# Will this change to a Trainium2 kernel pass its check?

The kernel runs 3 model parts in a row (gemma, jetmoe, whisper) on the 8 cores of one Trainium2 chip. It is written with Tile and Bass and kept as a source tree under src/, which a build step joins into one file. The check builds it, runs it in the instruction-level simulator with the race detector on, and compares the outputs with a reference. The source before the change passes.

## The change

~~~diff
--- a/src/common/plan.py
+++ b/src/common/plan.py
@@ -130,6 +130,7 @@
         "self_pT": 6,
         "self_mix": 5,
         "memT": (0, 1),
+        "kv_first": (4, 6),
         "kv": (2, 3, 4),
         "kv_last": (6, 7),
         "columns": (5, 6),
--- a/src/jetmoe/down.py
+++ b/src/jetmoe/down.py
@@ -103,7 +103,7 @@
     b = k.bank
     loads, queue = k.stream.listed(beside)
     done = loads | {
-        (p.rows[3], 2): [k.y_send[LAST], k.yw, k.const.ident, b[6], b[7]],
+        (p.rows[3], 2): [k.y_send[LAST], k.yw, k.const.ident, b[6], b[7], k.warm.zeros],
         (p.full[3], 1): [k.hid, *piece_slots(k, FIRST, len(DOWN))],
         (p.cut[2], 1): [b[4]],
         (p.cut[3], 1): [b[5]],
--- a/src/schedule.py
+++ b/src/schedule.py
@@ -16,7 +16,7 @@
 from src.jetmoe.plan import add_slots, place_gates, place_last_bank, place_ring
 from src.jetmoe.route import load_slots_in_use
 from src.whisper.config import D as D_WHISPER
-from src.whisper.loads import load_first, load_third, second_loads
+from src.whisper.loads import load_first, second_loads
 from src.whisper.order import (
     background, before_x, first_norm, first_residual, mix, mlp_half as whisper_mlp, queries, scores, second_residual,
     self_attention, spread_vectors,
@@ -96,7 +96,6 @@
         sum_batch(j, i, dummies=8 if i == 0 else 0)
         hand_on(j, i)
     last_rows(j, second_loads(w))
-    load_third(w)
     place_middle(w)
     open_exchange(w)
     collect_first(j)
--- a/src/whisper/cross_kv.py
+++ b/src/whisper/cross_kv.py
@@ -8,7 +8,8 @@
         pt = k.map.bank("memT", [P, 5, P], BF16, turn=half)
         k.last = turn(k.nc, k.const.ident, [(pt[:, a, :], k.mem[f][:, 5 * half + a :: NK]) for a in range(5)])
         dst = k.memT[:, 5 * half : 5 * half + 5, ts(f, P)]
-        return lambda: copy(k.nc, (DVE, ACT)[half], dst, pt[:])
+        engine = (DVE, ACT)[half] if f else ACT
+        return lambda: copy(k.nc, engine, dst, pt[:])
     return unit
 def k_heads(k, f, n, bank):
     cell = {}
@@ -60,7 +61,7 @@
 def reads(name, pending):
     return pending[0] == "T" and name[0] != "T" and pending[1] == name[1]
 def kv_units(k):
-    k.kv_banks, turns = "kv", count()
+    k.kv_banks, turns = "kv_first", count()
     def bank(shape):
         return k.map.bank(k.kv_banks, shape, turn=next(turns))
     units = vector_units(k, bank)
--- a/src/whisper/layer_norm.py
+++ b/src/whisper/layer_norm.py
@@ -7,7 +7,7 @@
     nc, tile = k.nc, k.map.tile
     st = tile("keep", "ln1_st", [T, 3, 6], F32)
     for n, (lo, hi) in enumerate(CHUNKS):
-        nc.vector.bn_stats(out=st[:, n, :], in_=k.x[:, lo:hi])
+        k.x_here = nc.vector.bn_stats(out=st[:, n, :], in_=k.x[:, lo:hi])
     mv = tile("keep", "ln1_mv", [T, 2], F32)
     nc.vector.bn_aggr(out=mv[:], in_=st[:])
     rstd = tile("keep", "ln1_rstd", [T, 1], F32)
--- a/src/whisper/loads.py
+++ b/src/whisper/loads.py
@@ -17,12 +17,12 @@
     k.stream.section("whisper_first", [*vectors(k), *w_qkv])
 def second_loads(k):
     return [mem(k, 0), *halves(k.w_ck, by_partition(k.ins["w_ck"]))]
-def load_third(k):
+def load_third(k, after):
     wo = k.ins["w_o"][:, :].rearrange("(i r) c -> r i c", r=320)
     mid = k.ins["w_o"][:, :].rearrange("(i r) c -> i r c", r=320)[:, 128:192].rearrange("i (s q) c -> i s (q c)", q=2)
     full = Load([k.w_oO], [(k.w_oO[:, 0::2], wo[0:128]), (k.w_oO[:, 1::2], wo[192:320])])
     middle = Load([k.w_oC], [(k.w_oC[:].rearrange("p q c -> p (q c)"), mid)])
-    k.stream.section("whisper_third", [mem(k, 1), mem(k, 2), full, middle, mem(k, 3)], window=[(3, 3)])
+    k.stream.section("whisper_third", [mem(k, 1), mem(k, 2), full, middle, mem(k, 3)], after=after, window=[(3, 3)])
 def middle_loads(k):
     w_cq, up_bias = whole(k.w_cq, by_partition(k.ins["w_cq"])), whole(k.b_up, as_row(k.ins["b_up"]))
     groups = [mem(k, 4), w_cq, mem(k, 5), up_bias], halves(k.w_cv, by_partition(k.ins["w_cv"]))
--- a/src/whisper/order.py
+++ b/src/whisper/order.py
@@ -8,7 +8,7 @@
 )
 from src.whisper.cross_kv import kv_units, reads, swap_k, swap_v
 from src.whisper.layer_norm import ln1_normalize, ln1_transpose
-from src.whisper.loads import late_loads, middle_loads
+from src.whisper.loads import late_loads, load_third, middle_loads
 from src.whisper.mlp import (
     down, exchange_partials, final_residual, fold_up, fold_up_columns, gather_output, mlp, reduce_columns, store,
 )
@@ -30,9 +30,14 @@
     k.late = late_loads(k)
     k.middle = middle_loads(k)
 def first_norm(k, meanwhile):
+    k.bg.run("k_bias T00 T01")
+    k.bg.settle()
     ln1_normalize(k)
-    k.bg.run("T00 T01")
-    k.warm(3, 4)
+    load_third(k, k.x_here)
+    k.bg.run("K00 K01")
+    k.bg.settle()
+    k.kv_banks = "kv"
+    k.warm(2, 5)
     ln1_transpose(k)
     out = residual_columns(k)
     project_qkv(k, 0)
@@ -48,7 +53,7 @@
     self_scores(k, 0)
     self_scores(k, 1)
     evacuate_v(k)
-    run("k_bias K00a K01a")
+    run("T10 T11")
     k.warm(2, 0)
     self_softmax(k, 0)
     self_softmax(k, 1)
@@ -56,40 +61,42 @@
     k.warm(1, 0)
     self_mix_o(k)
     gather_mix_o(k)
-    run("K00b")
+    k.bg.settle()
+    run("K10a")
     self_transposes_c(k)
-    run("T10")
+    run("T20")
     self_scores(k, 2)
-    run("T11")
+    run("T21")
     self_softmax(k, 2)
-    run("K01b T20")
+    run("K10b K11")
+    k.stream.behind(k.middle[0], k.last)
     self_mix_transpose(k, (2,))
     k.warm(1, 4)
     self_mix_c(k)
     gather_mix_c(k)
     row_tables(k)
     clear_middle_head(k)
-    run("K10 K11 T21")
-    k.stream.behind(k.middle[0], k.last)
+    run("K20 K21 T30")
 def first_residual(k):
     run = k.bg.run
-    run("M0 own K20")
+    run("T31 M0 own")
+    k.bg.settle()
     k.res1 = residual(k, "residual", k.xb, 4, 0, "res1")
-    o_projection(k, lambda: run("K21 T30"), lambda: run("T31"))
+    o_projection(k, lambda: run("K30 T40"), lambda: run("T41"))
     k.stream.behind(k.middle[1], k.sums_sent)
 def queries(k):
     bg = k.bg
-    bg.run("norms K30")
-    bg.run("T40 K31")
+    bg.run("norms K31")
+    bg.loads += k.late
+    bg.run("T50 K40")
     fold_cq(k)
-    bg.loads += k.late
-    bg.run("T41 M2")
+    bg.run("T51 M2")
     spread_cq(k)
-    bg.run("K40")
+    bg.run("K41")
     swap_k(k, 0, 4)
-    bg.run("T50 T51 K41")
+    bg.run("K50")
     cross_q(k)
-    bg.run("K50 K51 M4 v_bias", load=False)
+    bg.run("K51 M4 v_bias", load=False)
     swap_cq(k)
     cross_q_tiles(k)
     bg.settle()
~~~

## Review

The diff adds a bank entry kv_first on banks 4 and 6 in src/common/plan.py and points kv_units at it. Which other names of the bank table use banks 4 and 6?

~~~text
$ cat -n src/common/plan.py | sed -n '95,174p'
95	        "row_x": 7,
96	        "row_z": 0,
97	        "sum_y": 0,
98	        "sum_x": 6,
99	        "sum_z": 0,
100	        "x1T": 0,
101	        "r2": 6,
102	        "w_gate": (4, 2),
103	        "w_up": (5, 3),
104	        "w_gate_section": (0, 2, 4),
105	        "w_up_section": (1, 3, 5),
106	        "y2": (6, 7),
107	    },
108	    "jetmoe": {
109	        "route": 5,
110	        "weigh": 4,
111	        "all": tuple(range(N_BANKS)),
112	        "x_turned": (6, 0),
113	        "shared": (0, 0, 6, 0),
114	        "shared_turned": (6, 7),
115	        "shared_rows": (6, 7),
116	        "gathered": (1, 2, 3, 4, 5, 7),
117	        "dense": (1, 2, 3, 6),
118	        "cut": ({"vector": 0, "scalar": 1}, {"vector": 2, "scalar": 3}, {"vector": 4}, {"scalar": 5}),
119	        "turned": ((6, 7), (0, 1), (6, 7), (6, 7)),
120	        "sums": ({"vector": 0, "scalar": 1}, {"vector": 2, "scalar": 3}, {"vector": 2}, {"scalar": 3}),
121	    },
122	    "whisper": {
123	        "hT": (7, 5),
124	        "x_own": 4,
125	        "qk": 6,
126	        "v": 7,
127	        "qkT": 5,
128	        "qkcT": 7,
129	        "self_scores": (6, 5, 7),
130	        "self_pT": 6,
131	        "self_mix": 5,
132	        "memT": (0, 1),
133	        "kv": (2, 3, 4),
134	        "kv_last": (6, 7),
135	        "columns": (5, 6),
136	        "gram": 7,
137	        "cq_rows": 0,
138	        "cq_gb": 5,
139	        "cq": 7,
140	        "cqT": 7,
141	        "cqcT": 5,
142	        "cross_scores": (0, 3),
143	        "cross_pT": (0, 1, 3, 4),
144	        "norm": 0,
145	        "cross_mix": (2, 5),
146	        "up_rows": (0, 1),
147	        "upgb": 4,
148	        "x2T": 7,
149	        "up": (0, 1, 2, 3, 4),
150	        "spread3": 6,
151	        "down": (7, 5, 0),
152	        "reduce": 4,
153	    },
154	}
~~~

Lines 108-153 show that kv_first's banks 4 and 6 are also x_own and qk in whisper, and that jetmoe turns and cuts use banks 4, 6 and 7. The order.py hunks move K00, K01 and load_third into first_norm. In what order do first_norm and before_x emit work, and what settles the banks before x_own and qk?

~~~text
$ cat -n src/whisper/order.py | sed -n '1,80p'
1	from src.common.order import Background, look_back
2	from src.common.spread import feature_columns
3	from src.whisper.columns import co_projection, o_projection, residual
4	from src.whisper.config import CW, NK, T
5	from src.whisper.cross_attn import (
6	    cross_mix, cross_norm, cross_out, cross_q, cross_q_tiles, cross_qc_tile, cross_scores, cross_softmax,
7	    cross_spread, cross_transpose, fold_cq, spread_cq, swap_cq,
8	)
9	from src.whisper.cross_kv import kv_units, reads, swap_k, swap_v
10	from src.whisper.layer_norm import ln1_normalize, ln1_transpose
11	from src.whisper.loads import late_loads, middle_loads
12	from src.whisper.mlp import (
13	    down, exchange_partials, final_residual, fold_up, fold_up_columns, gather_output, mlp, reduce_columns, store,
14	)
15	from src.whisper.prologue import clear_middle_head, constants, core_registers, qkv_bias, residual_columns, row_tables
16	from src.whisper.self_attn import (
17	    evacuate_qk, evacuate_v, gather_mix_c, gather_mix_o, project_qkv, self_mix_c, self_mix_o, self_mix_transpose,
18	    self_scores, self_softmax, self_transposes, self_transposes_c, swap_c,
19	)
20	def before_x(k):
21	    k.nc.scalar.preload_act_table_set("natural_log_exp_and_others")
22	    constants(k)
23	    core_registers(k)
24	def spread_vectors(k, banks):
25	    a, b = (bank[:] for bank in banks)
26	    feature_columns(k, k.rowsA, k.lnA, a[:, 0 : 2 * NK].rearrange("p (a n) -> p a n", n=2))()
27	    qkv_bias(k, b[0:T, 0 : 3 * CW].rearrange("t (n c) -> t n c", n=3))
28	def background(k):
29	    k.bg = Background(k, kv_units(k), reads)
30	    k.late = late_loads(k)
31	    k.middle = middle_loads(k)
32	def first_norm(k, meanwhile):
33	    ln1_normalize(k)
34	    k.bg.run("T00 T01")
35	    k.warm(3, 4)
36	    ln1_transpose(k)
37	    out = residual_columns(k)
38	    project_qkv(k, 0)
39	    project_qkv(k, 1)
40	    out()
41	    evacuate_qk(k)
42	    swap_c(k)
43	    project_qkv(k, 2)
44	    meanwhile()
45	def self_attention(k):
46	    run = k.bg.run
47	    self_transposes(k)
48	    self_scores(k, 0)
49	    self_scores(k, 1)
50	    evacuate_v(k)
51	    run("k_bias K00a K01a")
52	    k.warm(2, 0)
53	    self_softmax(k, 0)
54	    self_softmax(k, 1)
55	    self_mix_transpose(k, (0, 1))
56	    k.warm(1, 0)
57	    self_mix_o(k)
58	    gather_mix_o(k)
59	    run("K00b")
60	    self_transposes_c(k)
61	    run("T10")
62	    self_scores(k, 2)
63	    run("T11")
64	    self_softmax(k, 2)
65	    run("K01b T20")
66	    self_mix_transpose(k, (2,))
67	    k.warm(1, 4)
68	    self_mix_c(k)
69	    gather_mix_c(k)
70	    row_tables(k)
71	    clear_middle_head(k)
72	    run("K10 K11 T21")
73	    k.stream.behind(k.middle[0], k.last)
74	def first_residual(k):
75	    run = k.bg.run
76	    run("M0 own K20")
77	    k.res1 = residual(k, "residual", k.xb, 4, 0, "res1")
78	    o_projection(k, lambda: run("K21 T30"), lambda: run("T31"))
79	    k.stream.behind(k.middle[1], k.sums_sent)
80	def queries(k):
~~~

The bank table shows no release rule for the banks, so that rule is still open. The schedule.py hunk removes load_third(w) before place_middle(w). Which jetmoe calls come before and after first_norm, and when does the background list start?

~~~text
$ cat -n src/schedule.py | sed -n '62,135p'
62	    shared_tile(j, 0)
63	    gather(j, 2)
64	    turn_half(j, 2, 0)
65	    shared_tile(j, 1)
66	    turn_half(j, 2, 1)
67	    end_gemma(g)
68	def jetmoe(g, j, w):
69	    store_gemma(g, range(NT - 1))
70	    look_back(g.nc, [g.out_all[NT - 1]])
71	    add_slots(j, RING)
72	    load_ring(j, EARLY, RING)
73	    store_gemma(g, [NT - 1])
74	    last_tiles(j)
75	    g.map.free("rows")
76	    j.map.free("hidden")
77	    fall_back(j)
78	    j.map.free("keep", "temp")
79	    place_x(w)
80	    gate_projection(j, w.x_landing)
81	    load_ring(j, RING, None)
82	    up_projection(j)
83	def jetmoe_to_whisper(j, w):
84	    def hand_on(k, i):
85	        cols = batch_columns(i)
86	        n = min(cols.stop, D_WHISPER) - cols.start
87	        if n > 0:
88	            to_everyone(k.ex, w.x_landing, slice(cols.start, cols.start + n), k.near[i][0:OWN:TB, 0, 0:n])
89	    rows(j)
90	    place_first(w)
91	    load_first(w)
92	    w.warm = Warm(w, j.warm.zeros)
93	    before_x(w)
94	    spread_vectors(w, [j.bank[b] for b in j.map.banks("turned")[0]])
95	    for i in range(LAST):
96	        sum_batch(j, i, dummies=8 if i == 0 else 0)
97	        hand_on(j, i)
98	    last_rows(j, second_loads(w))
99	    load_third(w)
100	    place_middle(w)
101	    open_exchange(w)
102	    collect_first(j)
103	    background(w)
104	def whisper(j, w):
105	    place_small(w)
106	    first_norm(w, lambda: last_sums(j))
107	    end(j)
108	    place_late(w)
109	    self_attention(w)
110	    first_residual(w)
111	    store(j, 0)
112	    queries(w)
113	    settle(j)
114	    scores(w)
115	    store(j, 1)
116	    store(j, 2)
117	    mix(w)
118	    second_residual(w)
119	    whisper_mlp(w)
120	def run_program(g, j, w):
121	    gemma(g, j)
122	    gemma_to_jetmoe(g, j)
123	    jetmoe(g, j, w)
124	    jetmoe_to_whisper(j, w)
125	    whisper(j, w)
~~~

Line 106 gives last_sums as meanwhile, and background follows collect_first at lines 102-103; line 92 hands j.warm.zeros to w.warm. The down.py hunk adds k.warm.zeros to a done list. Which work uses banks 4 to 7 last?

~~~text
$ cat -n src/jetmoe/down.py | sed -n '60,139p'
60	        nc.tensor.wait_ge(p.rows[g - 1], 2)
61	    elif g == 1:
62	        nc.tensor.wait_ge(p.cut[0], len(CUT_BANKS[0]))
63	    for u, b in enumerate(TURN_BANKS[g]):
64	        tb = k.bank[b][:].bitcast(BF16)
65	        for a in range(n):
66	            mm = nc.tensor.transpose(tb[:, ts(a, P)], k.yw[:, first + a, u].rearrange("p s r -> p (s r)"), ident[:])
67	            p.signal(mm, *[p.turned[g]] * (a == n - 1))
68	def copy_rows(k, p, g, name):
69	    u, width = ("vector", "scalar").index(name), GROUPS[g][1] * P
70	    i, at = in_batch(g)
71	    src, dst = k.bank[TURN_BANKS[g][u]][:].bitcast(BF16)[:, 0:width], k.y_send[i][:, u, at : at + width]
72	    step(getattr(k.nc, name), [(p.turned[g], u + 1)], lambda: copy(k.nc, (DVE, ACT)[u], dst, src), p.rows[g])
73	FIRST = COMPLETE[1] + 1
74	SHARED_BEHIND = {n: n - 1 for n in range(1, TB + 1)}
75	TURN_BEHIND = COMPLETE[0] + 2
76	def piece_slots(k, first, end):
77	    return k.ring.holding(2 * N_PIECES + first, 2 * N_PIECES + end)
78	def down_section(k, p):
79	    b = k.bank
80	    done = {
81	        (p.sent, TB): [k.s_send, k.hs_all, k.wsd],
82	        (p.rows[0], 2): [k.y_send[0], b[6], b[7]],
83	        (p.rows[1], 2): [k.y_send[1], b[0], b[1], b[2], b[3], k.yw, k.const.ident],
84	        (p.full[1], 1): [b[4], b[5], k.hid, *piece_slots(k, 0, FIRST)],
85	    }
86	    with critical(k, "down", done):
87	        for n in range(FIRST):
88	            down_pieces(k, p, [n])
89	            if n in SHARED_BEHIND:
90	                see_hidden(k, p, N_BANKS)
91	                shared_down_products(k, p, SHARED_BEHIND[n])
92	            if n == TURN_BEHIND:
93	                turn_windows(k, p, 0)
94	        turn_windows(k, p, 1)
95	        take_shared_rows(k, p)
96	        for name in ("vector", "scalar"):
97	            for g in (0, 1):
98	                cut_windows(k, p, g, name)
99	            for g in (0, 1):
100	                copy_rows(k, p, g, name)
101	        k.nc.gpsimd.wait_ge(p.freed, SEND_BEHIND)
102	def last_rows_section(k, p, beside):
103	    b = k.bank
104	    loads, queue = k.stream.listed(beside)
105	    done = loads | {
106	        (p.rows[3], 2): [k.y_send[LAST], k.yw, k.const.ident, b[6], b[7]],
107	        (p.full[3], 1): [k.hid, *piece_slots(k, FIRST, len(DOWN))],
108	        (p.cut[2], 1): [b[4]],
109	        (p.cut[3], 1): [b[5]],
110	    }
111	    with critical(k, "last_rows", done):
112	        down_pieces(k, p, range(FIRST, len(DOWN)))
113	        k.nc.sync.wait_ge(p.freed, 2 * N_PIECES + FIRST + 1)
114	        k.stream.issue(queue, ())
115	        k.warm(4, TURN_BANKS[2][0])
116	        for g in (2, 3):
117	            turn_windows(k, p, g)
118	        for name in ("vector", "scalar"):
119	            for g in (2, 3):
120	                cut_windows(k, p, g, name)
121	            for g in (2, 3):
122	                copy_rows(k, p, g, name)
~~~

Nothing printed so far shows when a bank of kv_units is taken, so that part of the order is open. The cross_kv.py hunks change the T copy engine and the initial bank name. When do k_bias, T and K units take their banks, how many parts has each, and which engine empties each?

~~~text
$ cat -n src/whisper/cross_kv.py | sed -n '1,80p'
1	from itertools import count
2	from src.common.matmul import accumulate, affine, copy, turn
3	from src.common.types import ACT, ALU, BF16, DVE, P, ts
4	from src.whisper.config import HF, NF, NK
5	from src.whisper.prologue import vector_units
6	def transpose(k, f, half):
7	    def unit():
8	        pt = k.map.bank("memT", [P, 5, P], BF16, turn=half)
9	        k.last = turn(k.nc, k.const.ident, [(pt[:, a, :], k.mem[f][:, 5 * half + a :: NK]) for a in range(5)])
10	        dst = k.memT[:, 5 * half : 5 * half + 5, ts(f, P)]
11	        return lambda: copy(k.nc, (DVE, ACT)[half], dst, pt[:])
12	    return unit
13	def k_heads(k, f, n, bank):
14	    cell = {}
15	    dst, bias = k.kn[:, HF * n + 128 * f : HF * n + 128 * f + 128], k.b_ckf[:, n : n + 1]
16	    cols = slice(192 * n, 192 * n + 128)
17	    def multiply(half):
18	        pairs = [(k.w_ck[half][:, a, cols], k.memT[:, 5 * half + a, ts(f, P)]) for a in range(5)]
19	        k.last = accumulate(k.nc, cell["ps"][:], pairs, first=half == 0, last=half == 1)
20	    def first():
21	        cell["ps"] = bank([P, P])
22	        multiply(0)
23	    def second():
24	        multiply(1)
25	        ps = cell["ps"]
26	        if n == 0:
27	            return lambda: k.nc.vector.tensor_scalar(out=dst, in0=ps[:], scalar1=bias, scalar2=None, op0=ALU.add)
28	        return lambda: affine(k.nc, ACT, dst, ps[:], 1.0, bias)
29	    def whole():
30	        first()
31	        return second()
32	    return first, second, whole
33	def k_middle(k, f, bank):
34	    def unit():
35	        ps = bank([P, P])
36	        for a in range(NK):
37	            for b in range(2):
38	                k.nc.tensor.matmul(
39	                    ps[64 * b : 64 * b + 64, :], lhsT=k.w_ck[a // 5][:, a % 5, 128:192],
40	                    rhs=k.memT[:, a, ts(f + b, P)], start=a == 0, stop=a == NK - 1,
41	                )
42	        def out():
43	            for b in range(2):
44	                half = slice(64 * b, 64 * b + 64)
45	                affine(k.nc, ACT, k.kco[0:64, ts(f + b, P)], ps[half, :], 1.0, k.b_ckf[half, 2:3])
46	        return out
47	    return unit
48	def v_frames(k, f, bank):
49	    cell = {}
50	    def pairs(half):
51	        return [(k.memT[:, 5 * half + a, ts(f, P)], k.w_cv[half][:, a, :]) for a in range(5)]
52	    def first():
53	        cell["ps"] = bank([P, 320])
54	        k.last = accumulate(k.nc, cell["ps"][:], pairs(0), last=False)
55	    def second():
56	        ps = cell["ps"]
57	        k.last = accumulate(k.nc, ps[:], pairs(1), first=False)
58	        return lambda: k.nc.vector.tensor_tensor(out=k.vn[:, f, :], in0=ps[:], in1=k.b_cvb[:], op=ALU.add)
59	    return first, second
60	def reads(name, pending):
61	    return pending[0] == "T" and name[0] != "T" and pending[1] == name[1]
62	def kv_units(k):
63	    k.kv_banks, turns = "kv", count()
64	    def bank(shape):
65	        return k.map.bank(k.kv_banks, shape, turn=next(turns))
66	    units = vector_units(k, bank)
67	    for f in range(NF):
68	        v = v_frames(k, f, bank)
69	        for n in range(2):
70	            units[f"T{f}{n}"] = transpose(k, f, n)
71	            for part, unit in zip(("a", "b", ""), k_heads(k, f, n, bank)):
72	                units[f"K{f}{n}{part}"] = unit
73	            units[f"V{f}{n}"] = v[n]
74	        if f % 2 == 0:
75	            units[f"M{f}"] = k_middle(k, f, bank)
76	    return units
77	def swap_k(k, lo, hi):
78	    at = slice(128 * lo, 128 * hi)
79	    def moves(par):
80	        other = (1 - par) * HF
~~~

Lines 64-76 take a bank when a unit runs, so k_bias, K00 and K01 take banks 4, 6 and 4 if k_bias takes one. Where are bg.run, bg.settle, stream.section and Warm defined, and which lines use warm.zeros, x_here, kv_banks and load_third?

~~~text
$ grep -rnE 'def section|def behind|def listed|def issue|class |def settle|def run\b|def run\(|def critical|def bank\(|\.zeros|x_here|kv_banks|load_third|def vector_units|def last_sums|def collect_first|def look_back|def end\(' src
src/jetmoe/order.py:105:def collect_first(k):
src/jetmoe/order.py:108:def last_sums(k):
src/jetmoe/order.py:111:def end(k):
src/jetmoe/order.py:113:def settle(k):
src/jetmoe/routed.py:9:class Pipeline:
src/jetmoe/routed.py:25:class Projection:
src/jetmoe/routed.py:29:    def run(self, order, before=()):
src/whisper/cross_kv.py:63:    k.kv_banks, turns = "kv", count()
src/whisper/cross_kv.py:64:    def bank(shape):
src/whisper/cross_kv.py:65:        return k.map.bank(k.kv_banks, shape, turn=next(turns))
src/whisper/prologue.py:51:def vector_units(k, bank):
src/whisper/order.py:97:    k.kv_banks = "kv_last"
src/whisper/loads.py:20:def load_third(k):
src/schedule.py:19:from src.whisper.loads import load_first, load_third, second_loads
src/schedule.py:92:    w.warm = Warm(w, j.warm.zeros)
src/schedule.py:99:    load_third(w)
src/gemma/order_mlp.py:84:def end(k):
src/common/registers.py:7:class CoreIndex:
src/common/arena.py:10:class Arena:
src/common/arena.py:33:    def bank(self, layer, bank, shape, dtype, name):
src/common/arena.py:37:class Space:
src/common/arena.py:49:    def bank(self, what, shape, dtype=F32, turn=0):
src/common/spread.py:20:class SplitSpread:
src/common/stream.py:7:class Load:
src/common/stream.py:22:class Stream:
src/common/stream.py:35:    def section(self, name, loads, after=None, window=()):
src/common/stream.py:43:    def listed(self, loads):
src/common/stream.py:52:    def issue(self, queue, window):
src/common/stream.py:66:    def behind(self, pieces, earlier):
src/common/order.py:3:def run(steps, count=None):
src/common/order.py:17:def look_back(nc, tiles):
src/common/order.py:24:class Warm:
src/common/order.py:26:        self.k, self.zeros = k, zeros
src/common/order.py:29:        out, zeros = self.place(bank), self.zeros
src/common/order.py:32:class Background:
src/common/order.py:37:    def run(self, names, load=True):
src/common/order.py:45:    def settle(self):
src/common/constants.py:2:class Constants:
src/common/steps.py:2:def critical(k, name, done):
src/common/steps.py:12:    def behind(*waits):
(57 lines in all)
~~~

The grep puts Stream in src/common/stream.py, Warm and Background in src/common/order.py, and critical in src/common/steps.py. load_third now passes after=k.x_here to Stream.section. What does after wait for, what does window gate, and how does listed release the loaded tiles to the done list?

~~~text
$ cat -n src/common/stream.py | sed -n '1,80p'
1	from dataclasses import dataclass
2	from src.common.order import start_after
3	from src.common.steps import critical
4	from src.common.types import P
5	N_SEMS = 24
6	@dataclass
7	class Load:
8	    tiles: list
9	    pieces: list
10	def by_partition(ap):
11	    rest = " ".join("abc"[: len(ap.shape) - 1])
12	    return ap.rearrange(f"(p k) {rest} -> p k {rest}", p=P)
13	def by_tile(ap):
14	    rest = " ".join("abc"[: len(ap.shape) - 1])
15	    return ap.rearrange(f"(t p) {rest} -> p t {rest}", p=P)
16	def as_row(ap):
17	    return ap.rearrange("(o n) -> o n", o=1)
18	def in_steps(tile, src, step):
19	    return Load([tile], [(tile[:, i : i + step], src[:, i : i + step]) for i in range(0, tile.shape[1], step)])
20	def whole(tile, src):
21	    return Load([tile], [(tile[:], src)])
22	class Stream:
23	    def __init__(self, tc, sems):
24	        self.tc, self.nc, self.sems = tc, tc.nc, sems
25	        self.turns = sems.many("load", N_SEMS)
26	        self.began = sems.one("stream_began")
27	        self.turn = 0
28	    def _listed(self, load, counts, done):
29	        for dst, src in load.pieces:
30	            sem = self.turns[self.turn % N_SEMS]
31	            self.turn += 1
32	            counts[sem] = counts.get(sem, 0) + 16
33	            done.setdefault((sem, counts[sem]), []).extend(load.tiles)
34	            yield sem, counts[sem], dst, src
35	    def section(self, name, loads, after=None, window=()):
36	        done, queue = self.listed(loads)
37	        with critical(self, name, done) as section:
38	            if after is not None:
39	                start_after(self.tc, section, after)
40	            if (self.began, 1) in done:
41	                self.nc.sync.nop().then_inc(self.began, 1)
42	            self.issue(queue, window)
43	    def listed(self, loads):
44	        counts, done, queue = {}, {}, []
45	        for load in loads:
46	            if isinstance(load, Load):
47	                queue.extend(self._listed(load, counts, done))
48	            else:
49	                done.setdefault((self.began, 1), []).extend(load.listed())
50	                queue.append(load)
51	        return done, queue
52	    def issue(self, queue, window):
53	        sync, landed = self.nc.sync, []
54	        for item in queue:
55	            if not isinstance(item, tuple):
56	                item.load(sync)
57	                continue
58	            sem, value, dst, src = item
59	            in_flight = [n for first, n in window if len(landed) >= max(first, n)]
60	            if in_flight:
61	                sync.wait_ge(*landed[-in_flight[-1]])
62	            if len(landed) >= N_SEMS:
63	                sync.wait_ge(*landed[-N_SEMS])
64	            sync.dma_start(out=dst, in_=src).then_inc(sem, 16)
65	            landed.append((sem, value))
66	    def behind(self, pieces, earlier):
67	        for n, (dst, src) in enumerate(pieces):
68	            load = self.nc.sync.dma_start(out=dst, in_=src)
69	            if n == 0:
70	                start_after(self.tc, load.ins, earlier)
71	    def aside(self, engine, pieces):
72	        for dst, src in pieces:
73	            engine.dma_start(out=dst, in_=src)
~~~

The grep names Warm at line 24 and Background at line 32 of src/common/order.py, and k.bg.settle is called anew in first_norm. When does a background unit emit its copy, what does settle flush, and which memory does Warm write and read?

~~~text
$ cat -n src/common/order.py | sed -n '1,62p'
1	from concourse import mybir
2	from src.common.types import P
3	def run(steps, count=None):
4	    while count is None or count > 0:
5	        try:
6	            next(steps)
7	        except StopIteration:
8	            return
9	        if count is not None:
10	            count -= 1
11	def start_after(tc, what, earlier, reason="keep bulk loads out of the exchange's way"):
12	    data = mybir.DependencyInfo(mybir.DependencyClass.Sync, mybir.DependencyReason.DATA)
13	    tc.add_manual_dep(what, earlier.ins.name, data, reason=reason)
14	def ignore(tc, later, earlier, reason):
15	    for one in earlier:
16	        tc.declare_no_dep(later.ins, one.ins, reason=reason)
17	def look_back(nc, tiles):
18	    nc.sync.keepalive_nop([nc.sync.lower_ap(tile[:]) for tile in tiles])
19	WIDTH = 512
20	def make_zeros(k, region):
21	    zeros = k.map.tile(region, "zeros", [P, WIDTH])
22	    k.nc.vector.memset(zeros[:], 0.0)
23	    return zeros
24	class Warm:
25	    def __init__(self, k, zeros, place=None):
26	        self.k, self.zeros = k, zeros
27	        self.place = place or (lambda bank: k.map.bank(bank, [P, WIDTH]))
28	    def __call__(self, count, bank):
29	        out, zeros = self.place(bank), self.zeros
30	        for _ in range(count):
31	            self.k.nc.tensor.matmul(out[:], zeros[:, 0:P], zeros[:], start=True, stop=True)
32	class Background:
33	    def __init__(self, k, units, needs):
34	        self.k, self.units, self.needs = k, units, needs
35	        self.evacuate, self.pending = None, ""
36	        self.loads = []
37	    def run(self, names, load=True):
38	        for name in names.split():
39	            assert not self.pending or not self.needs(name, self.pending), (name, self.pending)
40	            after = self.units.pop(name)()
41	            self.settle()
42	            self.evacuate, self.pending = after, name
43	            if self.loads and load:
44	                self.k.stream.behind([self.loads.pop(0)], self.k.last)
45	    def settle(self):
46	        if self.evacuate:
47	            self.evacuate()
48	        self.evacuate, self.pending = None, ""
~~~

The grep listed last_sums and collect_first in src/jetmoe/order.py without their bodies. The K copies now come before the last_sums that first_norm receives. Starting at src/jetmoe/order.py, which banks do the last sums take?

~~~text
$ cat -n src/jetmoe/order.py | sed -n '78,120p'
78	    for b in range(last):
79	        shared_turn(k, b, k.hs[b])
80	    keep_own_rows(k)
81	def fall_back(k):
82	    with k.tc.If(k.overflows > 0, label="dense"):
83	        dense(k)
84	def gate_projection(k, *hand_over):
85	    place_experts(k)
86	    k.p = Pipeline(k)
87	    open_exchange(k, *hand_over)
88	    gate_section(k, k.p)
89	def up_projection(k):
90	    arrivals = shared_gather(k)
91	    place_routed(k)
92	    up_section(k, k.p)
93	    for arrival in arrivals:
94	        arrival.wait()
95	    place_send(k)
96	def rows(k):
97	    down_section(k, k.p)
98	    k.map.free("sg", "hs_all")
99	    shared_rows_exchange(k)
100	    k.arrivals = [send_rows(k, i) for i in range(LAST)]
101	def last_rows(k, beside):
102	    last_rows_section(k, k.p, beside)
103	    k.map.free(*(f"slot{i}" for i in range(RING)), "routed")
104	    k.arrivals.append(send_rows(k, LAST))
105	def collect_first(k):
106	    for i in range(LAST):
107	        collect(k, i)
108	def last_sums(k):
109	    sum_batch(k, LAST)
110	    collect(k, LAST)
111	def end(k):
112	    k.map.free("rows", "early", "arrive")
113	def settle(k):
114	    k.ex.settle()
115	    k.ex.settle_root()
~~~

Lines 105-110 give last_sums as sum_batch(LAST) then collect, without banks, so that stays open. Hazards: banks 4 and 6 against last_sums, x_own and qk; zeros after the last_rows release; tiles K00, K01 or load_third need before place_late; sync blocked behind x_here. Where are kn, b_ckf, w_oO, mem and sum_batch set?

~~~text
$ grep -rnE 'def place_(first|middle|small|late)|"kn"|k\.b_ckf.*=|"b_ckf"|"w_oO"|"memT",|def mem\(|"mem|def sum_batch|def place_x|"k_bias"|tile_critical|done\.items|make_zeros|"zeros"|place_bank|\.warm = |after=|freed_by|"ln1_st"' src
src/jetmoe/order.py:1:from src.common.order import Warm, make_zeros
src/jetmoe/order.py:27:    k.warm = Warm(k, make_zeros(k, "zeros"), lambda bank: k.bank[bank])
src/jetmoe/routed.py:84:    freed_by_act = {(0, PER_BANK * b): lambda b=b: wait(p.gated, b + 1) for b in range(N_BANKS)}
src/jetmoe/routed.py:88:        Projection(k, p, 1).run(other_rows(0), freed_by_act)
src/jetmoe/loads.py:17:def load_ring(k, first, end, window=None, after=None):
src/jetmoe/loads.py:18:    k.stream.section(f"ring{first}", [k.ring.feed(first, k.pieces[first:end], window)], after=after)
src/jetmoe/combine.py:51:def sum_batch(k, i, dummies=0):
src/whisper/cross_kv.py:8:        pt = k.map.bank("memT", [P, 5, P], BF16, turn=half)
src/whisper/config.py:15:    spec = {"mem": ("hbm", None)}
src/whisper/plan.py:4:def place_x(k):
src/whisper/plan.py:7:def place_first(k):
src/whisper/plan.py:15:    k.mem = [m.tile("load2", f"mem{f}", [P, D]) for f in range(4)]
src/whisper/plan.py:17:    k.w_oO = m.tile("load3", "w_oO", [P, N_CORES, CW])
src/whisper/plan.py:29:    k.b_ckf = m.tile("keep", "b_ckf", [P, 3], F32)
src/whisper/plan.py:37:def place_middle(k):
src/whisper/plan.py:39:    k.mem += [m.tile("w_mid", f"mem{f}", [P, D]) for f in (4, 5)]
src/whisper/plan.py:48:    k.memT = m.tile("memT", "memT", [P, NK, HF])
src/whisper/plan.py:49:    k.kn = m.tile("kv", "kn", [P, 2 * HF])
src/whisper/plan.py:52:def place_small(k):
src/whisper/plan.py:65:def place_late(k):
src/whisper/loads.py:13:def mem(k, f):
src/whisper/loads.py:14:    return whole(k.mem[f], by_tile(k.ins["mem"])[:, f])
src/whisper/layer_norm.py:8:    st = tile("keep", "ln1_st", [T, 3, 6], F32)
src/schedule.py:25:def early_pieces(j, end, after=None):
src/schedule.py:28:    load_ring(j, first, end, window=2, after=after)
src/schedule.py:92:    w.warm = Warm(w, j.warm.zeros)
src/gemma/order_attention.py:1:from src.common.order import Warm, make_zeros, run
src/gemma/order_attention.py:22:    k.warm = Warm(k, make_zeros(k, "w2"))
src/gemma/loads.py:45:    k.stream.section(f"gemma_gate_up{g}", [main_rows(k, name, g, 8) for name in ("w_gate", "w_up")], after=after)
src/common/stream.py:35:    def section(self, name, loads, after=None, window=()):
src/common/order.py:20:def make_zeros(k, region):
src/common/order.py:21:    zeros = k.map.tile(region, "zeros", [P, WIDTH])
src/common/plan.py:44:    "zeros": (_GEMMA["wr"][0] + 8192, 1024),
src/common/plan.py:71:    "memT": _on("slot9", 0, 16384),
src/common/plan.py:132:        "memT": (0, 1),
src/common/steps.py:3:    return k.tc.tile_critical(name=name, done={key: [as_ap(tile) for tile in tiles] for key, tiles in done.items()})
~~~

The grep puts memT and kn in place_middle (src/whisper/plan.py:48-49) and b_ckf at line 29, ahead of first_norm, so none of these three waits on place_late. It puts sum_batch at src/jetmoe/combine.py:51. Which banks and engines does sum_batch take for the last batch?

~~~text
$ cat -n src/jetmoe/combine.py | sed -n '1,80p'
1	from src.common.exchange import dealt
2	from src.common.handover import store_on_root
3	from src.common.matmul import copy, product, turn_out
4	from src.common.types import ACT, ALU, BF16, DVE, F32, P, SP, ts
5	from src.jetmoe.config import BATCHES, CAP, E, GROUPS, IN_SBUF, OWN, QOWN, SUM_BANKS, TB, WIN, batch_columns, in_batch
6	def owned_mask(k):
7	    k.mask_own = k.map.tile("route", "mask_own", [OWN, E], BF16)
8	    k.nc.vector.tensor_scalar(k.mask_own[:], k.gates_own[:], 0.0, None, ALU.not_equal)
9	def owned_products(k):
10	    for i, (lhsT, rhs) in enumerate(((k.own_before[:], k.total[:]), (k.lower[0:OWN, 0:OWN], k.mask_own[:]))):
11	        product(k.nc, k.route_ps[0:OWN, 32 + i * E : 32 + (i + 1) * E], lhsT, rhs)
12	def owned_positions(k):
13	    k.own_pos = k.map.tile("route", "own_pos", [OWN, 2, E], F32)
14	    copy(k.nc, DVE, k.own_pos[:].rearrange("m a e -> m (a e)"), k.route_ps[0:OWN, 32 : 32 + 2 * E])
15	def weigh_rows(k):
16	    nc, tile = k.nc, k.map.tile
17	    ext, loc, r1, weight = (tile("route", name, [OWN, E], F32) for name in ("ext", "loc", "r1", "weight"))
18	    nc.vector.tensor_scalar(ext[:], k.own_pos[:, 0, :], float(CAP - WIN), 0.0, ALU.subtract, ALU.max)
19	    nc.vector.tensor_tensor(loc[:], k.own_pos[:, 1, :], ext[:], ALU.add)
20	    nc.vector.scalar_tensor_tensor(r1[:], loc[:], 1.0, k.mask_own[:], ALU.add, ALU.mult)
21	    copy(nc, DVE, weight[:], k.gates_own[:])
22	    k.q = tile("route", "q", [OWN, 2, E, 16], BF16)
23	    index = k.iota1[0:OWN, 0:WIN].rearrange("p (u r) -> p u r", u=2)
24	    for e in range(E):
25	        nc.vector.tensor_scalar(
26	            k.q[:, :, e, :], index, r1[:, e : e + 1], weight[:, e : e + 1], ALU.is_equal, ALU.mult
27	        )
28	def weigh_turn(k):
29	    turn_out(k, "weigh", ACT, k.weigh[:], [k.q[:, u].rearrange("p e r -> p (e r)") for u in range(2)])
30	def send_rows(k, i):
31	    return k.ex.everyone(k.y_recv[i][:], k.y_send[i][:], tracked=i == 0, **dealt(2))
32	def sum_places(k, g):
33	    width, (_, at) = GROUPS[g][1] * P // len(SUM_BANKS[g]), in_batch(g)
34	    for n, (name, b) in enumerate(SUM_BANKS[g].items()):
35	        yield slice(at + n * width, at + (n + 1) * width), k.bank[b][0:OWN, 0:width], name
36	def start_sums(k, g):
37	    at = batch_columns(in_batch(g)[0]).start
38	    for cols, ob, _ in sum_places(k, g):
39	        sx = k.sx[:, at + cols.start : at + cols.stop]
40	        k.nc.tensor.matmul(ob, k.pair[:], sx, start=True, stop=False, skip_group_check=True)
41	def finish_sums(k, g):
42	    rows = k.y_recv[in_batch(g)[0]]
43	    for cols, ob, _ in sum_places(k, g):
44	        for u in range(2):
45	            k.nc.tensor.matmul(
46	                ob, k.weigh[:, u, :], rows[:, u, cols], start=False, stop=u == 1, skip_group_check=True
47	            )
48	def copy_sums(k, g):
49	    for cols, ob, name in sum_places(k, g):
50	        copy(k.nc, DVE if name == "vector" else ACT, k.near[in_batch(g)[0]][0:OWN, 0, cols], ob)
51	def sum_batch(k, i, dummies=0):
52	    for g in BATCHES[i]:
53	        start_sums(k, g)
54	    k.warm(dummies, k.map.banks("turned")[0][0])
55	    k.arrivals[i].wait()
56	    for g in BATCHES[i]:
57	        finish_sums(k, g)
58	        copy_sums(k, g)
59	def collect(k, i):
60	    near, far = k.near[i], k.far[i]
61	    def place(rank):
62	        if rank < IN_SBUF[i]:
63	            return near[ts(rank % 2, OWN), rank // 2, :]
64	        return far[0][ts(rank - IN_SBUF[i], OWN), :]
65	    landing = [near[:], *(rows[:, :] for rows in far)]
66	    k.ex.root(place, near[0:OWN, 0, :], landing)
67	def store(k, i):
68	    cols, n = batch_columns(i), IN_SBUF[i] * QOWN
69	    out = k.out[:, cols].rearrange("(b q) f -> b q f", b=TB)
70	    near = [(out[b, 0:n, :].rearrange("(a q) f -> q a f", q=2 * QOWN), k.near[i][b:P:TB, :, :]) for b in range(TB)]
71	    far = [(out[:, n:P, :], rows[:, :].rearrange("(q b) f -> b q f", b=TB)) for rows in k.far[i]]
72	    store_on_root(k, {SP: near + far})
~~~

Lines 51-58 take their banks from SUM_BANKS, likely the plan's sums: banks 2 and 3 for groups 2 and 3, apart from 4 and 6. Following vector_units (src/whisper/prologue.py:51) and clear_middle_head, now behind middle loads: which tiles does k_bias read and write, does its unit take a bank, and what does the clear overwrite?

~~~text
$ cat -n src/whisper/prologue.py | sed -n '14,93p'
14	        setattr(k, name, value)
15	def constants(k):
16	    nc = k.nc
17	    nc.gpsimd.memset(k.mask[:], 0.0)
18	    select(nc, k.mask[:], ALU.is_ge, MASKED, 0, 1, -1)
19	    nc.vector.memset(k.second[:, 0:1], 0.0)
20	    nc.vector.memset(k.second[:, 1:2], 1.0)
21	    nc.vector.memset(k.eps[:], EPS)
22	    for t in (k.QA, k.QB, k.QC):
23	        nc.vector.memset(t[:], 0.0)
24	    with nc.allow_low_precision("sums of one 1 and zeros"):
25	        by_row = k.const.ident[:].rearrange("p (r s) -> p s r", s=16)
26	        nc.vector.tensor_reduce(out=k.every16[:], in_=by_row, axis=AX, op=ALU.add)
27	def clear_middle_head(k):
28	    for t in (k.kco, k.kcr):
29	        k.nc.gpsimd.memset(t[64:128, :], 0.0)
30	def row_tables(k):
31	    nc = k.nc
32	    nc.gpsimd.memset(k.sel[:], 1.0)
33	    nc.gpsimd.memset(k.tok[:], 0.0)
34	    nc.gpsimd.memset(k.tokC[:], 0.0)
35	    for j, n in enumerate((NA, NB)):
36	        select(nc, k.sel[:, j, 0:64], ALU.is_ge, 0.0, n - 1, -1, 0)
37	        select(nc, k.sel[:, j, 64:128], ALU.is_ge, 0.0, -n, 1, 0)
38	        cols = k.tok[:, j, 0:NA] if j == 0 else k.tok[:, j, NA:T]
39	        select(nc, cols, ALU.not_equal, 1.0, 0, 1, -1)
40	        select(nc, cols, ALU.not_equal, 1.0, -n, 1, -1)
41	    select(nc, k.tokC[:], ALU.not_equal, 1.0, -2 * NB, 1, -1)
42	def qkv_bias(k, ps):
43	    spread_row(k, ps, k.b_qkv[:])
44	    copy(k.nc, ACT, k.b_qkvb[:], ps)
45	def own_columns(k, m):
46	    return bass.ds(k.col0 + m, CW // 2, 2)
47	def residual_columns(k):
48	    pt = k.map.bank("x_own", [80, 2, T], BF16)
49	    turn(k.nc, k.const.ident, [(pt[:, m, :], k.x[:, own_columns(k, m)]) for m in range(2)])
50	    return lambda: copy(k.nc, DVE, k.xb[:], pt[:])
51	def vector_units(k, bank):
52	    nc = k.nc
53	    def k_bias():
54	        ps = bank([P, 3])
55	        for n in range(2):
56	            gather_columns(k, ps[:, n : n + 1], k.b_ck[:, 192 * n : 192 * n + 128])
57	        for lo in (0, 64):
58	            gather_columns(k, ps[lo : lo + 64, 2:3], k.b_ck[:, 128:192])
59	        return lambda: copy(nc, DVE, k.b_ckf[:], ps[:])
60	    def norms():
61	        return feature_columns(k, k.rowsB, k.lnB, bank([P, NK, 4]))
62	    def own():
63	        ps = bank([80, 2, 7])
64	        for m in range(2):
65	            product(nc, ps[:, m, 0:4], k.rowsB[:, own_columns(k, m)], k.const.ident[:4, :4])
66	            gather_columns(k, ps[:, m, 4:7], k.rowsO[:, m::2])
67	        return lambda: copy(nc, DVE, k.own[:], ps[:])
68	    def v_bias():
69	        ps = bank([P, 320])
70	        spread_row(k, ps[:], k.b_cv[:])
71	        return lambda: copy(nc, ACT, k.b_cvb[:], ps[:])
72	    return dict(k_bias=k_bias, norms=norms, own=own, v_bias=v_bias)
~~~

The last lines answer: k_bias takes a bank, reads b_ck, writes b_ckf on DVE, and the clear writes rows 64 to 127 of kco and kcr. Turns 0, 1, 2 therefore give k_bias, K00, K01 banks 4, 6, 4. Still open: kv memory, late loads before fold_cq, zeros in done. Does the changed kernel pass?

## Verdict

1. The change runs k_bias, T00, T01, K00 and K01 in first_norm, before last_sums (src/schedule.py:106), and delays load_third until the last bn_stats over x (k.x_here).
2. Banks: last_sums uses the SUM_BANKS banks (src/jetmoe/combine.py:32-58). These are likely the sums of src/common/plan.py:120, banks 2 and 3 for groups 2 and 3. The old kv banks 2, 3, 4 would have met them. The turns at src/whisper/cross_kv.py:63-65 with kv_first give k_bias 4, K00 6, K01 4. Banks 4 and 6 stand in the done list of last_rows (src/jetmoe/down.py:106-108). settle emits the K01 copy before x_own (4) and qk (6). K10a, turn 3, takes bank 2 after last_sums.
3. Background order: settle before K00 and K10a meets the assertion at src/common/order.py:39; before K30 the pending unit would be own, which the assertion lets pass.
4. Placement: memT, kn and b_ckf are placed before first_norm (src/whisper/plan.py:29-49).
5. load_third: section restarts its counts but the turn order is unchanged, because place_middle, open_exchange, collect_first and background likely open no section. x comes from hand_on, emitted earlier, so a cycle through sync is unlikely.
6. Late loads: six units of queries still pop them, T50 to K50. Their placement was not read: open.
7. Zeros: its release follows PE order through turned and rows[3]; later users of its memory were not read: open. The kv region is also open.
8. The bank collision weighs most and does not fire, so a pass is likely.

Forecast: passes.

## The check

~~~text
tile_stack_gemma_jetmoe_whisper_b.py: 50 modules, 3287 lines
Relative error of output 0 in the simulator: 7.878e-03
Relative error of output 1 in the simulator: 8.922e-03
Relative error of output 2 in the simulator: 1.004e-02
1 passed
~~~

## What the pass rests on

The changed kernel passed with the relative errors of all three outputs near 1e-2, but the run does not show why. The earlier grep showed Arena.bank and Space.bank in src/common/arena.py. How does Arena.bank make the tile of a bank, and does it hand over from a bank tile that is still to be used, such as those of last_sums?

~~~text
$ cat -n src/common/arena.py | sed -n '1,75p'
1	from src.common.plan import BANKS, BANK_BYTES, N_BANKS, PLAN, SBUF_BYTES
2	from src.common.types import BF16, F32, I32
3	_BYTES = {BF16: 2, F32: 4, I32: 4}
4	_ALIGN = 32
5	def bytes_of(shape, dtype):
6	    size = _BYTES[dtype]
7	    for n in shape[1:]:
8	        size *= n
9	    return -(-size // _ALIGN) * _ALIGN
10	class Arena:
11	    def __init__(self, sbuf, psum):
12	        self.sbuf, self.psum = sbuf, psum
13	        self.claims = {}
14	        self.names = set()
15	        self.bank_tiles = 0
16	    def claim(self, layer, region):
17	        key = layer, region
18	        if key not in self.claims:
19	            start, size = PLAN[layer][region]
20	            assert start % _ALIGN == 0 and start + size <= SBUF_BYTES, key
21	            for other, (lo, hi, _) in self.claims.items():
22	                assert start + size <= lo or hi <= start, f"{key} lies on {other}, which is not free"
23	            self.claims[key] = [start, start + size, 0]
24	        return self.claims[key]
25	    def tile(self, layer, region, name, shape, dtype):
26	        claim, size = self.claim(layer, region), bytes_of(shape, dtype)
27	        start, end, used = claim
28	        assert start + used + size <= end, f"{layer} {region}: no room for {name}, {used} + {size} of {end - start}"
29	        assert (layer, name) not in self.names, f"two tiles of {layer} are named {name}"
30	        self.names.add((layer, name))
31	        claim[2] += size
32	        return self.sbuf.tile(list(shape), dtype, name=f"{layer}_{name}", offset=start + used)
33	    def bank(self, layer, bank, shape, dtype, name):
34	        assert 0 <= bank and bank + -(-bytes_of(shape, dtype) // BANK_BYTES) <= N_BANKS
35	        self.bank_tiles += 1
36	        return self.psum.tile(list(shape), dtype, name=f"{layer}_{name}_{self.bank_tiles}", offset=bank * BANK_BYTES)
37	class Space:
38	    def __init__(self, arena, layer):
39	        self.arena, self.layer = arena, layer
40	    def tile(self, region, name, shape, dtype=BF16):
41	        return self.arena.tile(self.layer, region, name, shape, dtype)
42	    def tiles(self, region, specs):
43	        return {name: self.tile(region, name, *spec) for name, *spec in specs}
44	    def free(self, *regions):
45	        for region in regions:
46	            del self.arena.claims[self.layer, region]
47	    def banks(self, what):
48	        return BANKS[self.layer][what]
49	    def bank(self, what, shape, dtype=F32, turn=0):
50	        bank = BANKS[self.layer].get(what, what)
51	        bank = bank[turn % len(bank)] if isinstance(bank, tuple) else bank
52	        return self.arena.bank(self.layer, bank, shape, dtype, what)
~~~

Lines 33-36 show that each bank call asks psum.tile for a new tile at the bank's offset and checks no live owner. Line 103 of src/schedule.py and line 106 leave last_sums to use jetmoe bank tiles afterwards. How does lib/concourse handle an overlapping tile placed at an offset: a release, a slot wait, or an error?

~~~text
$ grep -rnE 'tile slot|implicit.*release|overlap|released|use.after|alive' lib/concourse/tile.py
(library or docs, not printed)
~~~

Those lines of lib/concourse/tile.py did not show the rule for a tile at a given offset. Which lines of the library set out how a tile with an offset waits for the tile below it?

~~~text
$ grep -rnE 'tile slot|offset=|offset: int|same (bytes|address)|older tile|last use|earlier tile|tile_release|release_tile' lib/concourse
(library or docs, not printed)
~~~

That grep showed the parameter offset at lib/concourse/tile_rust.pyi line 128, in the stub of the tile method of a pool, but no rule. What does an explicit offset do to an older tile on the same bytes, and to a later use of that older tile?

~~~text
$ cat -n lib/concourse/tile_rust.pyi | sed -n '105,180p'
(library or docs, not printed)
~~~

The stub shows that a tile accepts an offset but not what that does to an older tile there; that rule stays unseen. Lines 51-58 of src/jetmoe/combine.py write the jetmoe bank tiles in last_sums, after K01. Does the kernel still pass when k_bias, K00 and K01 take banks 2 and 3, likely those of the last sums?

kv_first keeps k_bias, K00 and K01 off banks 2 and 3, which the last sums likely use. With banks 2 and 3 in kv_first, k_bias asks for a new tile on bank 2 in first_norm, before last_sums has written and copied the older jetmoe tile there. The new tile likely waits for the release of the older tile, and its matmuls on the tensor engine stand ahead of the matmuls of last_sums that must come before that release. The kernel should then end in a deadlock of Tile's scheduler at the build.

~~~diff
--- a/src/common/plan.py
+++ b/src/common/plan.py
@@ -130,7 +130,7 @@
         "self_pT": 6,
         "self_mix": 5,
         "memT": (0, 1),
-        "kv_first": (4, 6),
+        "kv_first": (2, 3),
         "kv": (2, 3, 4),
         "kv_last": (6, 7),
         "columns": (5, 6),
~~~

A deadlock at the build is likely: Tile's scheduler should report that a whisper kv_first tile on bank 2 waits for a slot which the jetmoe tile of last_sums still holds, and no simulator run should start.

~~~text
tile_stack_gemma_jetmoe_whisper_b.py: 50 modules, 3287 lines
E   concourse.bass_interp.DeadlockException: Deadlock detected!
E   Tile whisper_kv_first_117_7960 (needed by I-7961, InstMatmult from src/common/matmul.py:12) is waiting for a slot of tag 'offset=4096 bytes=2048 bufs=1 align_bytes=32' of pool 'psum' (bufs=1); all of that tag's slots are held by jetmoe_all_107_4088.
E   If the tiles on a line above must be live at the same time, raise bufs= for their tag or give some of them another tag.
E   If tiles on the same bytes must be live at the same time, give one of them other bytes, for example with offset= or a larger ring window.
Core 0 deadlocked waiting for tile slot whisper_kv_first_117_7960 (space=PSUM, bytes=262144, tag=Some("offset=4096 bytes=2048 bufs=1 align_bytes=32_psum_98")) in I-7961
(cores stuck: [0]; every core's waits and its program are in check.log)
1 failed
~~~

## Why

In src/common/plan.py, kv_first puts k_bias, K00 and K01 on banks 4, 6 and 4, and first_norm emits them before last_sums. With kv_first on banks 2 and 3 instead, Tile's scheduler deadlocked at the build: a matmul on whisper_kv_first_117_7960, at offset 4096 (bank 2), waited for the slot held by jetmoe_all_107_4088. By docs/trainium-docs/programming-models/02-tile.md, the first write to an SBUF or PSUM tile placed with offset= waits for the last use of tiles that were written on those bytes before it. That this use lies in last_sums is likely, but the message does not name it. The runs do not isolate bank 3, the later load_third, the added settles or zeros.

In these runs, kv tiles taken after last_sums held on banks 2, 3 and 4, whereas one taken on bank 2 before it deadlocked.

Read before the verdict: src/common/plan.py:95-174, src/whisper/order.py:1-80, src/schedule.py:62-135, src/jetmoe/down.py:60-139, src/whisper/cross_kv.py:1-80, src/common/stream.py:1-80, src/common/order.py:1-62, src/jetmoe/order.py:78-120, src/jetmoe/combine.py:1-80, src/whisper/prologue.py:14-93.
